# Will this change to a Trainium2 kernel pass its check?

The kernel runs 3 model parts in a row (commandr, nemotron, minicpmd) on the 8 cores of one Trainium2 chip. It is written with Tile and Bass and kept as a source tree under src/, which a build step joins into one file. The check builds it, runs it in the instruction-level simulator with the race detector on, and compares the outputs with a reference. The source before the change passes.

## The change

~~~diff
--- a/src/commandr/layer.py
+++ b/src/commandr/layer.py
@@ -100,14 +100,14 @@
         scatter(2, late)
         norm.sum()
         add_up(k, b, 1, late)
-        filler.fill(4)
+        filler.fill(6)
         flip()
         finish(2, r)
         norm.sum()
         norm.rows()
         r.gather_rows(everyone, mine)
         add_up(k, b, 2, late)
-        filler.fill(4)
+        filler.fill(2)
     k.stream.release(everyone[0:1, 0:16])
 def last_buffers(b):
     i = NEXT_OWN % 2
--- a/src/minicpmd/attention.py
+++ b/src/minicpmd/attention.py
@@ -92,6 +92,8 @@
         k.nc.scalar.activation(out=out, in_=ps[:, :, 0 : HALF * HEADS], func=ACT.Exp, scale=SCALE)
         k.nc.scalar.activation(out=b.pnew[:, s, :], in_=new[:, s, :], func=ACT.Exp, scale=SCALE)
     for s in range(SEQ):
+        if s == SEQ - 1:
+            k.stream.hold()
         ps, view = scores(k, b, s, pairs[s % 2])
         find_max(k, b, s, view, new)
         turn(s + 1)
--- a/src/minicpmd/ffn.py
+++ b/src/minicpmd/ffn.py
@@ -2,6 +2,9 @@
 from src.common.hw import BF, F32, P
 from src.minicpmd.config import B, FF, FT, KT, LAST
 from src.minicpmd.loads import FFN_STEP
+def prepare(k, b):
+    b.hid = k.arena.get("m.hid", [P, FT, B], BF)
+    k.nc.gpsimd.memset(b.hid[0:LAST, FT - 1, :], 0.0)
 def weight(k, part, t, m):
     at = min(m * P, FF - P)
     return k.stream[f"m.{part}.{t // FFN_STEP * FFN_STEP}"][:, t % FFN_STEP, at : at + P]
@@ -21,7 +24,6 @@
         both.append(ps)
     gate, up = both
     t = k.arena.get("m.gate", [P, FT, B], F32)
-    b.hid = k.arena.get("m.hid", [P, FT, B], BF)
     gated.tanh(nc, t[:], gate[:])
     gated.times_gate(nc, t[:], gate[:])
     for rows, m in ((slice(0, P), slice(0, FT - 1)), (slice(LAST, P), slice(FT - 1, FT))):
@@ -30,8 +32,7 @@
     half = KT // 2
     ps = k.arena.bank("mdown", [P, 2, 512], F32, bank)
     for t in range(KT):
-        rows = [slice(0, P)] * (FT - 1) + [slice(LAST, P)]
-        pairs = [(k.stream[f"m.down.{m}"][rows[m], t * P : (t + 1) * P], b.hid[rows[m], m, :]) for m in range(FT)]
+        pairs = [(k.stream[f"m.down.{m}"][:, t * P : (t + 1) * P], b.hid[:, m, :]) for m in range(FT)]
         gemm.accumulate(k, ps[:, t // half, t % half * B : (t % half + 1) * B], pairs)
     k.stream.free(*(f"m.down.{m}" for m in range(FT)))
     k.nc.vector.tensor_copy(out=out.rearrange("p (a f) -> p a f", a=2), in_=ps[:, :, 0 : half * B])
--- a/src/minicpmd/layer.py
+++ b/src/minicpmd/layer.py
@@ -36,6 +36,7 @@
     attention.run(k, b, ((0, 2), 4, 5, (6, 7)), turn)
 def finish(k, b, fills):
     r = mix.open_round(k, b)
+    ffn.prepare(k, b)
     mix.values(k, b, r, 4)
     fills[0]()
     mix.project(k, b, r, 5, fills[1])
--- a/src/minicpmd/loads.py
+++ b/src/minicpmd/loads.py
@@ -1,6 +1,6 @@
 from src.common.hw import P
 from src.common.stream import Load, in_runs, rows_by_tile
-from src.minicpmd.config import D, FF, FT, HC, KT, LAST, LAT, LT, NOPE, OK, OT, QD, ROPE, ST
+from src.minicpmd.config import D, FF, FT, HC, KT, LAT, LT, NOPE, OK, OT, QD, ROPE, ST
 STEP = KT // 10
 FFN_STEP = 2
 ASIDE = {("up", 18): "aside2"}
@@ -38,8 +38,8 @@
             src = rows_by_tile(k.ins[f"minicpmd_w_{part}"], i, i + FFN_STEP)
             res.append(Load(f"m.{part}.{i}", [P, FFN_STEP, FF], parts=in_runs(src, FF // 2), aside=ASIDE.get((part, i))))
     w = k.ins["minicpmd_w_down"]
-    for m in range(FT - 1):
-        res.append(Load(f"m.down.{m}", [P, D], parts=in_runs(w[m * P : (m + 1) * P, :])))
-    parts = [(lambda tile, fill=fill: fill(tile[LAST:P, :]), source) for fill, source in in_runs(w[FF - P + LAST : FF, :])]
-    return res + [Load(f"m.down.{FT - 1}", [P, D], parts=parts)]
+    for m in range(FT):
+        first = min(m * P, FF - P)
+        res.append(Load(f"m.down.{m}", [P, D], parts=in_runs(w[first : first + P, :])))
+    return res
 
--- a/src/minicpmd/mix.py
+++ b/src/minicpmd/mix.py
@@ -28,6 +28,7 @@
     recv = b.parts
     r.gather(recv[:], send[:].rearrange("p j b -> p (j b)"))
     r.close()
+    k.stream.release(recv[0:1, CORES - 1, 0:16])
     fill()
     b.x4 = k.arena.get("m.x4", [P, CORES // 2, OT * B], F32)
     parts = recv[:].rearrange("p (q h) f -> p q h f", h=2)
~~~

## Review

The diff moves the allocation of m.hid into ffn.prepare, called in finish after open_round, and adds stream.hold and stream.release calls. Where in src are hold, release, m.hid and the LAST constant defined and used, and where is filler.fill defined?

~~~text
$ grep -rnE 'def (hold|release|fill|free|get|bank)\b|\.hold\(|\.release\(|m\.hid|\bLAST\b' src
src/nemotron/layer.py:83:    k.stream.release(everyone[0:1, 0:16])
src/nemotron/attention.py:4:LAST = TOKENS - P
src/nemotron/attention.py:31:    unit(k, b, s_banks[1], P, LAST, b.pB, b.soft[:, 1])
src/nemotron/attention.py:34:    low = k.arena.bank("nflip", [P, HEADS, LAST], BF, flip_banks[1])
src/nemotron/attention.py:38:        nc.tensor.transpose(out=up[:, head, P:TOKENS], in_=b.pB[0:LAST, head, 0:P], identity=ident[0:LAST, 0:LAST])
src/nemotron/attention.py:39:        nc.tensor.transpose(out=low[0:LAST, head, :], in_=b.pB[0:LAST, head, P:TOKENS], identity=ident[0:LAST, 0:LAST])
src/nemotron/attention.py:41:    nc.scalar.copy(out=b.pTB[0:LAST, :, :], in_=low[0:LAST, :, :])
src/nemotron/attention.py:48:            nc.tensor.matmul(out[:, P:TOKENS], lhsT=b.v[0:LAST, 1, :], rhs=b.pTB[0:LAST, head, :], start=False, stop=True)
src/nemotron/qkv.py:21:            k.stream.hold()
src/commandr/layer.py:89:        k.stream.hold()
src/commandr/layer.py:111:    k.stream.release(everyone[0:1, 0:16])
src/common/filler.py:17:    def fill(self, us):
src/common/arena.py:26:    def get(self, name, shape, dtype, part=0):
src/common/arena.py:36:    def bank(self, name, shape, dtype, bank):
src/common/stream.py:34:    def free(self, *names):
src/common/stream.py:38:    def hold(self):
src/common/stream.py:40:    def release(self, arrival, ration=None):
src/minicpmd/config.py:16:LAST = 96
src/minicpmd/plan.py:56:            ("m.hid", FT * B * 2, "m.mix", "m.ffn"),
src/minicpmd/ffn.py:3:from src.minicpmd.config import B, FF, FT, KT, LAST
src/minicpmd/ffn.py:24:    b.hid = k.arena.get("m.hid", [P, FT, B], BF)
src/minicpmd/ffn.py:27:    for rows, m in ((slice(0, P), slice(0, FT - 1)), (slice(LAST, P), slice(FT - 1, FT))):
src/minicpmd/ffn.py:33:        rows = [slice(0, P)] * (FT - 1) + [slice(LAST, P)]
src/minicpmd/loads.py:3:from src.minicpmd.config import D, FF, FT, HC, KT, LAST, LAT, LT, NOPE, OK, OT, QD, ROPE, ST
src/minicpmd/loads.py:43:    parts = [(lambda tile, fill=fill: fill(tile[LAST:P, :]), source) for fill, source in in_runs(w[FF - P + LAST : FF, :])]
~~~

The grep placed hold and release at src/common/stream.py:38 and 40, and m.hid in src/minicpmd/plan.py:56 with names m.mix and m.ffn. What do hold and release do to the load queue?

~~~text
$ cat -n src/common/stream.py | sed -n '1,80p'
1	from src.common.hw import BF, F32, P, width
2	class Load:
3	    def __init__(self, name, shape, source=None, parts=None, begin=None, aside=None):
4	        self.name, self.shape = name, shape
5	        self.aside = aside
6	        self.parts = parts or [(lambda tile: tile[:], source)]
7	        self.begin = begin
8	    @property
9	    def bytes(self):
10	        n = width(BF)
11	        for s in self.shape[1:]:
12	            n *= s
13	        return n
14	LANES = {"sync": 16, "scalar": 3, "gpsimd": 6}
15	class Stream:
16	    def __init__(self, k, base, size):
17	        self.k, self.base, self.size = k, base, size
18	        self.queue = []
19	        self.aside = {}
20	        self.live = {}
21	        self.sems = {e: [k.tc.alloc_semaphore(f"load_{e}{i}") for i in range(n)] for e, n in LANES.items()}
22	        self.ration = None
23	        self.gates = {t: k.arena.get(f"k.gate{width(t)}", [1, 16], t) for t in (BF, F32)}
24	    def start(self, tile, parts, engine):
25	        sems = self.sems[engine]
26	        sem = sems.pop(0)
27	        sems.append(sem)
28	        with self.k.tc.tile_critical(name="load", done={(sem, 16 * len(parts)): [tile[:]]}):
29	            for out, source in parts:
30	                getattr(self.k.nc, engine).dma_start(out=out, in_=source).then_inc(sem, 16)
31	    def push(self, loads):
32	        self.queue += loads
33	        self.pump()
34	    def free(self, *names):
35	        for name in names:
36	            del self.live[name]
37	        self.pump()
38	    def hold(self):
39	        self.ration = 0
40	    def release(self, arrival, ration=None):
41	        self.ration = ration
42	        self.k.nc.sync.dma_start(out=self.gates[arrival.dtype][:], in_=arrival)
43	        self.pump()
44	    def open_aside(self, name):
45	        at, size, _, _ = self.k.arena.plan[name]
46	        self.aside[name] = (at - self.base, at - self.base + size)
47	    def room(self, load, nbytes):
48	        at, end = self.aside.get(load.aside, (0, 0))
49	        if at + nbytes <= end:
50	            self.aside[load.aside] = (at + nbytes, end)
51	            return at
52	        gaps, at = [], 0
53	        for first, end in sorted((first, end) for first, end, _ in self.live.values() if first >= 0) + [(self.size, 0)]:
54	            gaps.append((first - at, at))
55	            at = end
56	        return min((gap for gap in gaps if gap[0] >= nbytes), default=(0, None))[1]
57	    def pump(self):
58	        while self.queue and self.ration != 0:
59	            load = self.queue[0]
60	            nbytes = -(-load.bytes // 32) * 32
61	            at = self.room(load, nbytes)
62	            if at is None:
63	                return
64	            self.queue.pop(0)
65	            if self.ration:
66	                self.ration -= 1
67	            tile = self.k.arena.at(load.name, load.shape, BF, self.base + at)
68	            self.live[load.name] = (at, at + nbytes, tile)
69	            if load.begin:
70	                load.begin(tile)
71	                continue
72	            self.start(tile, [(store(tile), source) for store, source in load.parts], "sync")
73	    def __getitem__(self, name):
74	        assert name in self.live, f"{name} is not loaded; the ring holds {sorted(self.live)}"
75	        return self.live[name][2]
76	RUN = 512
77	def in_runs(source, run=RUN):
78	    n = source.shape[-1]
79	    cut = lambda x, i: x[(slice(None),) * (len(x.shape) - 1) + (slice(i, min(n, i + run)),)]
80	    return [(lambda tile, i=i: cut(tile, i), cut(source, i)) for i in range(0, n, run)]
~~~

In stream.py hold sets ration 0 and pump at line 58 then starts nothing until release resets it; line 74 asserts that a named load is live. From plan.py:56 found by the first grep: which phases hold m.hid, and which other tiles share its bytes?

~~~text
$ cat -n src/minicpmd/plan.py | sed -n '1,75p'
1	from src.common.hw import CORES, KB, P
2	from src.common.plan import CONST, LOW, pack
3	from src.minicpmd.config import B, D, FT, HC, HEADS, KT, LAT, LT, OK, OT, ROPE, SEQ, SLOT, ST
4	BUFFERS = {
5	    **pack(
6	        CONST + 9.5,
7	        [
8	            ("m.columns", (2 * KT + LT) * 4, "start", "end"),
9	            ("m.rows", P * 2, "start", "end"),
10	            ("m.turn", P * 2, "start", "end"),
11	            ("m.same", P * 2, "start", "end"),
12	            ("m.angle", 4 * 32, "start", "end"),
13	        ],
14	    ),
15	    **pack(LOW + 65.625, [("m.x", CORES * 96 * 2, "n.up", "m.mix"), ("m.recv", CORES * SLOT * 2, "n.up", "m.attn")]),
16	    **pack(
17	        LOW + 53.25,
18	        [
19	            ("m.sq", KT * B * 2, "n.down", "m.q"),
20	            ("m.h", KT * B * 2, "n.down", "m.q"),
21	            ("m.rstd", B * 4, "n.down", "m.q"),
22	            ("m.qsb", HC * B * 2, "n.down", "m.q"),
23	            ("m.kraw", B * 2, "n.down", "m.q"),
24	            ("m.ln", LT * B * 4, "n.down", "m.q"),
25	            ("m.ukT", LT * HC * P * 2, "n.down", "m.q"),
26	            ("m.send", CORES * SLOT * 2, "n.down", "m.q"),
27	        ],
28	    ),
29	    **pack(LOW, [(f"m.{part}T{i}", ST * width * 2, "m.attn", "m.attn") for i in range(2) for part, width in (("lat", LAT), ("rot", ROPE))]),
30	    **pack(LOW + 18, [("aside2", 6 * KB, "m.attn", "m.ffn")]),
31	    **pack(LOW + 53.25, [("m.pT", SEQ * ST * HEADS * 2, "m.attn", "m.attn")]),
32	    **pack(
33	        LOW + 42,
34	        [
35	            ("m.pnew", SEQ * HEADS * 2, "n.down", "m.attn"),
36	            ("m.top", SEQ * HEADS * 2, "n.down", "m.attn"),
37	            ("m.max", SEQ * 4, "n.down", "m.attn"),
38	            ("m.dg", SEQ * HEADS * 2, "n.down", "m.attn"),
39	            ("m.rinv", 2 * HEADS * 4, "n.down", "m.attn"),
40	            ("m.ctx", LT * HEADS * SEQ * 2, "n.down", "m.mix"),
41	        ],
42	    ),
43	    **pack(LOW + 62.25, [("m.qrot", 4 * SEQ * HEADS * 2, "n.down", "m.attn"), ("m.latrow", SEQ * LAT * 2, "n.down", "m.attn")]),
44	    **pack(
45	        LOW + 52.5,
46	        [
47	            ("m.send2", CORES * OK * SEQ * 2, "m.mix", "m.mix"),
48	            ("m.recv2", CORES * OK * SEQ * 2, "m.mix", "m.mix"),
49	            ("m.send3", OT * B * 2, "m.mix", "m.mix"),
50	            ("m.recv3", CORES * OT * B * 2, "m.mix", "m.mix"),
51	            ("m.x4", KT * B * 4, "m.mix", "m.final"),
52	            ("m.sq4", KT * B * 2, "m.mix", "m.ffn"),
53	            ("m.h4", KT * B * 2, "m.mix", "m.ffn"),
54	            ("m.rstd4", B * 4, "m.mix", "m.ffn"),
55	            ("m.gate", FT * B * 4, "m.mix", "m.ffn"),
56	            ("m.hid", FT * B * 2, "m.mix", "m.ffn"),
57	        ],
58	    ),
59	    **pack(LOW + 42, [("m.send4", KT * B * 2, "m.ffn", "m.final"), ("m.recv4", KT * B * 2, "m.ffn", "m.final"), ("m.mine", KT * B * 2 // CORES, "m.ffn", "m.final"), ("m.sums", KT * B * 2, "m.ffn", "m.final"), ("m.y", KT * B * 2, "m.ffn", "m.final"), ("m.ynat", D * 2, "m.ffn", "m.final")]),
60	}
~~~

Plan lines 44 to 57 pack m.hid last after LOW + 52.5, alive from m.mix to m.ffn; line 43 ends m.latrow at m.attn and line 15 ends m.x at m.mix. Following ffn.prepare from the diff: which rows and columns does the gate product write?

~~~text
$ cat -n src/minicpmd/ffn.py | sed -n '1,45p'
1	from src.common import gated, gemm
2	from src.common.hw import BF, F32, P
3	from src.minicpmd.config import B, FF, FT, KT, LAST
4	from src.minicpmd.loads import FFN_STEP
5	def weight(k, part, t, m):
6	    at = min(m * P, FF - P)
7	    return k.stream[f"m.{part}.{t // FFN_STEP * FFN_STEP}"][:, t % FFN_STEP, at : at + P]
8	def hidden(k, b, h, banks):
9	    nc = k.nc
10	    both = []
11	    for part, bank in zip(("gate", "up"), banks):
12	        ps = k.arena.bank("m" + part, [P, FT, B], F32, bank)
13	        for t in range(KT):
14	            for m in range(FT):
15	                nc.tensor.matmul(
16	                    ps[:, m, :], lhsT=weight(k, part, t, m), rhs=h[:, t, :],
17	                    start=t + m == 0, stop=t == KT - 1 and m == FT - 1, skip_group_check=True,
18	                )
19	            if (t + 1) % FFN_STEP == 0:
20	                k.stream.free(f"m.{part}.{t + 1 - FFN_STEP}")
21	        both.append(ps)
22	    gate, up = both
23	    t = k.arena.get("m.gate", [P, FT, B], F32)
24	    b.hid = k.arena.get("m.hid", [P, FT, B], BF)
25	    gated.tanh(nc, t[:], gate[:])
26	    gated.times_gate(nc, t[:], gate[:])
27	    for rows, m in ((slice(0, P), slice(0, FT - 1)), (slice(LAST, P), slice(FT - 1, FT))):
28	        gated.times_up(nc, b.hid[rows, m, :], t[rows, m, :], up[rows, m, :])
29	def down(k, b, out, bank):
30	    half = KT // 2
31	    ps = k.arena.bank("mdown", [P, 2, 512], F32, bank)
32	    for t in range(KT):
33	        rows = [slice(0, P)] * (FT - 1) + [slice(LAST, P)]
34	        pairs = [(k.stream[f"m.down.{m}"][rows[m], t * P : (t + 1) * P], b.hid[rows[m], m, :]) for m in range(FT)]
35	        gemm.accumulate(k, ps[:, t // half, t % half * B : (t % half + 1) * B], pairs)
36	    k.stream.free(*(f"m.down.{m}" for m in range(FT)))
37	    k.nc.vector.tensor_copy(out=out.rearrange("p (a f) -> p a f", a=2), in_=ps[:, :, 0 : half * B])
~~~

Plan lines 44 to 57 leave open when phase m.mix begins, and finish in the diff calls prepare after open_round. Who sets the phase names m.attn, m.mix and m.ffn, and where in src are finish and attention.run called and the sizes for MiniCPM D defined?

~~~text
$ grep -rnE 'm\.mix"|m\.attn"|m\.ffn"|attn\.finish|layer\.finish|attention\.run|open_round|open_aside|\.finish\(|at_phase|phase|^(B|D|FF|FT|HC|HEADS|KT|LAT|LT|OK|OT|SEQ|SLOT|ST|LOW|CONST|CORES|KB|P)\b.*=' src
src/nemotron/config.py:5:D = 3072
src/nemotron/config.py:6:KT = D // P
src/nemotron/config.py:8:HEADS = 3
src/nemotron/layer.py:26:    norm.finish(bank, mean, rstd, D, EPS)
src/nemotron/layer.py:52:    attention.run(k, b, ((0, 2), (6, 7), 0))
src/nemotron/layer.py:82:    k.stream.open_aside("aside1")
src/schedule.py:26:    k.stream.open_aside("aside0")
src/schedule.py:63:            k.stream.open_aside("aside2")
src/schedule.py:72:    minicpmd.finish(k, m, (turn_second_output, lambda: n_write.send(k, n), lambda: n_write.save(k, n, k.outs[1])))
src/commandr/norm.py:26:    rstd, shift = stats.finish(EPS)
src/commandr/config.py:6:D = 4096
src/commandr/config.py:7:KT = D // P
src/commandr/config.py:8:HEADS = 4
src/commandr/config.py:10:FF = 7168 // CORES
src/commandr/config.py:11:FT = FF // P
src/commandr/plan.py:50:    **pack(LOW + 69, [("c.ynat", TT * OWN * P * 2, "c.sum", "m.attn")]),
src/common/stream.py:44:    def open_aside(self, name):
src/common/plan.py:22:    "m.attn",
src/common/plan.py:23:    "m.mix",
src/common/plan.py:25:    "m.ffn",
src/common/plan.py:30:CONST, LOW, RING, TOP = 0, 12, 87, 207
src/common/hw.py:7:P = 128
src/common/hw.py:8:CORES = 8
src/common/hw.py:9:KB = 1024
src/minicpmd/mix.py:5:def open_round(k, b):
src/minicpmd/config.py:2:B = 32
src/minicpmd/config.py:3:SEQ = B // CORES
src/minicpmd/config.py:4:D = 2560
src/minicpmd/config.py:5:KT = D // P
src/minicpmd/config.py:6:HEADS = 40
src/minicpmd/config.py:7:HC = HEADS // CORES
src/minicpmd/config.py:10:LAT = 256
src/minicpmd/config.py:11:LT = LAT // P
src/minicpmd/config.py:13:ST = PAST // P
src/minicpmd/config.py:14:FF = 6400 // CORES
src/minicpmd/config.py:15:FT = 7
src/minicpmd/config.py:17:OT = 5
src/minicpmd/config.py:18:OK = 10
src/minicpmd/config.py:22:SLOT = K_AT + SEQ
src/minicpmd/layer.py:36:    attention.run(k, b, ((0, 2), 4, 5, (6, 7)), turn)
(65 lines in all)
~~~

In ffn.py lines 24 to 28 hid was allocated after the gate and up matmul passes; the grep showed schedule.py:72 passing turn_second_output as a fill to finish, and commandr/plan.py:50 putting c.ynat at LOW + 69 until m.attn. From schedule.py:72: what do the three fills call?

~~~text
$ cat -n src/schedule.py | sed -n '14,93p'
14	from src.nemotron import write as n_write
15	from src.nemotron.config import NEXT, OWN, TOKENS
16	def run_jobs(jobs):
17	    for _, start, finish in jobs:
18	        start()
19	        finish()
20	def first_layer(k, c, n, m):
21	    def constants():
22	        nemotron.turn_constants(k, n, (7, 5, 6))
23	        minicpmd.turn_constants(k, m, 7)
24	    commandr.project(k, c, constants)
25	    commandr.feed(k, c)
26	    k.stream.open_aside("aside0")
27	    norms.tables(k)
28	    n.x0 = k.arena.get("n.x0", [P, OWN, CORES, TOKENS], BF)
29	    norm = nemotron.column_norm(k, 0)
30	    c.parts = [c_write.Part(k, c, first, end) for first, end in ((0, C_OWN // 2), (C_OWN // 2, C_OWN))]
31	    commandr.hand_over(k, c, n.x0, norm, k.filler, lambda: c.parts[0].flip((7, 6, 3)))
32	    return norm
33	def second_layer(k, c, n, m, norm):
34	    c.parts[0].send()
35	    x = n.x0[:].rearrange("p j r t -> p (j r) t")
36	    nemotron.normalize(k, n, x, norm, "a", 1)
37	    nemotron.take_own(k, n, x)
38	    recv, part = commandr.last_buffers(c)
39	    def last_tiles(r):
40	        k.filler.drain()
41	        r.scatter(recv, part)
42	    def turn_first_output():
43	        commandr.add_up(k, c, 3, commandr.ALL, 6)
44	        c.parts[1].flip((3, 4, 7))
45	    norm = nemotron.column_norm(k, 5)
46	    r = nemotron.attend(k, n, lambda: c.parts[0].save(k.outs[0]), lambda: nemotron.open_middle(k, n, norm, recv))
47	    nemotron.middle(k, n, r, norm, last_tiles, turn_first_output)
48	    m.x = k.arena.get("m.x", [P, CORES, OWN * NEXT], BF)
49	    r = nemotron.open_hand_over(k, n, m.x[:])
50	    nemotron.normalize(k, n, n.x1[:].rearrange("p r j t -> p (r j) t"), norm, "m", 2)
51	    nemotron.feed(k, n)
52	    def add_fillers():
53	        minicpmd.prepare(k, m)
54	        k.filler.add(queries.absorb_weights(k, m, 3) + n_mlp.down_rest(k, n, (7, 6)))
55	    nemotron.hand_over(k, n, r, m.x[:], add_fillers, k.filler.fill)
56	    k.filler.fill(1)
57	def third_layer(k, c, n, m):
58	    def turn_cache(s):
59	        if s == 0:
60	            k.filler.drain()
61	            n_write.scatter(k, n)
62	            c.parts[1].send()
63	            k.stream.open_aside("aside2")
64	        if s == SEQ - 1:
65	            c.parts[1].save(k.outs[0])
66	        if s < SEQ:
67	            run_jobs(cache.flips(k, m, s, (6, 7, 2 * (s % 2), 2 * (s % 2) + 1)))
68	    def turn_second_output():
69	        n_write.add(k, n, (6, 7))
70	        n_write.flip(k, n, 6)
71	    minicpmd.attend(k, m, turn_cache)
72	    minicpmd.finish(k, m, (turn_second_output, lambda: n_write.send(k, n), lambda: n_write.save(k, n, k.outs[1])))
73	def run(tc, ins, outs):
74	    with ExitStack() as stack:
75	        k = setup.context(tc, ins, outs, stack)
76	        c, n, m = setup.start(k)
77	        norm = first_layer(k, c, n, m)
78	        second_layer(k, c, n, m, norm)
79	        third_layer(k, c, n, m)
~~~

The grep showed the phase names m.attn, m.mix and m.ffn in common/plan.py and finish opens with mix.open_round per the diff. From mix.py:5 in the grep: what do open_round, values and project issue, which of it is on gpsimd, and which bytes do they read around prepare and the new release?

~~~text
$ cat -n src/minicpmd/mix.py | sed -n '1,60p'
1	from src.common import gemm
2	from src.common.exchange import Round
3	from src.common.hw import ALU, BF, CORES, F32, P
4	from src.minicpmd.config import B, HEADS, LT, OK, OT, SEQ
5	def open_round(k, b):
6	    b.mixed = k.arena.get("m.recv2", [P, CORES, OK * SEQ], BF)
7	    b.parts = k.arena.get("m.recv3", [P, CORES, OT * B], BF)
8	    return Round(k, [b.mixed[:], b.parts[:]], 2).open()
9	def values(k, b, r, bank):
10	    ps = k.arena.bank("mval", [P, HEADS // 2, 2, SEQ], F32, bank)
11	    w = [k.stream[f"m.uv.{c}"] for c in range(LT)]
12	    for hp in range(HEADS // 2):
13	        gemm.accumulate(k, ps[:, hp, :, :], [(w[c][:, hp * P : (hp + 1) * P], b.ctx[:, c, 2 * hp : 2 * hp + 2, :]) for c in range(LT)])
14	    k.stream.free(*(f"m.uv.{c}" for c in range(LT)))
15	    send = k.arena.get("m.send2", [P, CORES // 2, 2 * OK, SEQ], BF)
16	    for i, rows in enumerate((slice(0, 64), slice(64, P))):
17	        src = ps[rows, :, i, :].unsqueeze(1).to_broadcast([64, CORES // 2, 2 * OK, SEQ])
18	        k.nc.vector.tensor_copy(out=send[rows, :, :, :], in_=src)
19	    r.scatter(b.mixed[:], send[:].rearrange("p a (h k) b -> p (a h) (k b)", h=2))
20	def project(k, b, r, bank, fill):
21	    ps = k.arena.bank("mo", [P, OT, B], F32, bank)
22	    w = k.stream["m.o"]
23	    for j in range(OT):
24	        gemm.accumulate(k, ps[:, j, :], [(w[:, i, j * P : (j + 1) * P], b.mixed[:, :, i * SEQ : (i + 1) * SEQ]) for i in range(OK)])
25	    k.stream.free("m.o")
26	    send = k.arena.get("m.send3", [P, OT, B], BF)
27	    k.nc.vector.tensor_copy(out=send[:], in_=ps[:])
28	    recv = b.parts
29	    r.gather(recv[:], send[:].rearrange("p j b -> p (j b)"))
30	    r.close()
31	    fill()
32	    b.x4 = k.arena.get("m.x4", [P, CORES // 2, OT * B], F32)
33	    parts = recv[:].rearrange("p (q h) f -> p q h f", h=2)
34	    x = b.x[:].rearrange("p r f -> p (r f)")[:, 0 : 4 * OT * B].rearrange("p (q f) -> p q f", q=4)
35	    k.nc.vector.tensor_tensor(out=b.x4[:], in0=parts[:, :, 0, :], in1=parts[:, :, 1, :], op=ALU.add)
36	    k.nc.vector.tensor_tensor(out=b.x4[:], in0=b.x4[:], in1=x, op=ALU.add)
~~~

mix.py lines 11 and 22 read m.uv and m.o before the new release, and schedule.py lines 58 to 67 run cache flips up to s = 3; mix.py shows no gpsimd line itself. From the diff's hold at s == SEQ - 1: which loads are queued, and in which size?

~~~text
$ grep -rnE 'Load\(|k\.stream|in_runs|def |push|for .* in range|^[A-Z_]+ = |c\.finish|arena\.get\("m\.(lat|rot)' src/minicpmd/loads.py
2:from src.common.stream import Load, in_runs, rows_by_tile
4:STEP = KT // 10
5:FFN_STEP = 2
6:ASIDE = {("up", 18): "aside2"}
8:def queries(k):
10:    res = [Load("m.uk", [P, LT, HC * NOPE], k.ins["minicpmd_w_uk"].rearrange("(c p) h e -> p c (h e)", p=P), aside="aside1")]
13:    for i in range(0, KT, STEP):
16:        res.append(Load(f"m.qkv.{i}", [P, STEP * (Q_COLS + KV_COLS)], parts=parts, aside="aside1"))
18:def q_weights(k, t, head):
20:    return k.stream[f"m.qkv.{t // STEP * STEP}"][:, at : at + P]
21:def kv_weights(k, t, first, last):
23:    return k.stream[f"m.qkv.{t // STEP * STEP}"][:, at + first : at + last]
24:def cache(k, s):
28:        res.append(Load(f"m.{part}.{s}", [P, ST * width], parts=in_runs(src)))
30:def mix(k):
32:    uv = [w_uv[:, c].rearrange("p h e -> p (h e)") for c in range(LT)]
33:    return [Load(f"m.uv.{c}", [P, D], parts=in_runs(w)) for c, w in enumerate(uv)] + [Load("m.o", [P, OK, OT * P], rows_by_tile(k.ins["minicpmd_w_o"], 0, OK))]
34:def ffn(k):
37:        for i in range(0, KT, FFN_STEP):
39:            res.append(Load(f"m.{part}.{i}", [P, FFN_STEP, FF], parts=in_runs(src, FF // 2), aside=ASIDE.get((part, i))))
41:    for m in range(FT - 1):
42:        res.append(Load(f"m.down.{m}", [P, D], parts=in_runs(w[m * P : (m + 1) * P, :])))
43:    parts = [(lambda tile, fill=fill: fill(tile[LAST:P, :]), source) for fill, source in in_runs(w[FF - P + LAST : FF, :])]
44:    return res + [Load(f"m.down.{FT - 1}", [P, D], parts=parts)]
~~~

loads.py lines 24 to 44 list cache, mix and ffn loads, but those lines did not show push order or frees, which stay open. The diff's other hunk moves filler time in commandr/layer.py: what stands between both fills, and which banks do flip and finish use?

~~~text
$ cat -n src/commandr/layer.py | sed -n '50,125p'
50	    b.xcol = residual.load(k)
51	    chunks = ffn.steps(k, b, ((2, 3), (0, 1)))
52	    next(chunks)
53	    qkv.rotate(k, b, TT - 1, (4, 5))
54	    next(chunks)
55	    for _ in attention.steps(k, b):
56	        next(chunks)
57	    b.xT = k.arena.get("c.xT", [P, OWN, TOKENS], BF)
58	    residual.flip(k, b.xcol, b.xT, (4, 5, 6))
59	    for _ in chunks:
60	        pass
61	    buffers.make_out(k, b)
62	def add_up(k, b, j, tokens, bank=None):
63	    recv, x, y = b.recv[j % 2][:, :, tokens], b.xT[:, j, tokens], b.yT[:, j, tokens]
64	    if bank is None:
65	        return exchange.fold_aside(k, y, k.arena.get("c.fold", [P, x.shape[1]], F32)[:], recv, x)
66	    ps = exchange.fold(k, bank, recv, [x])
67	    k.nc.scalar.copy(out=y, in_=ps[:])
68	def hand_over(k, b, x_next, norm, filler, flip):
69	    pipe = gemm.Pipe(k, "c_out")
70	    pieces = [out.piece(k, b, pipe, j, (1, 2, 3)) for j in range(NEXT_OWN)]
71	    filler.add(out.piece(k, b, pipe, NEXT_OWN, (4, 5)))
72	    early, late = slice(0, NEXT), slice(NEXT, TOKENS)
73	    def finish(j, r):
74	        add_up(k, b, j, early if j else ALL, 6 if j == NEXT_OWN - 1 else None)
75	        own = b.yT[:, j, early]
76	        wait = r.gather(x_next[:, j, :, :], own, held=j == 0)
77	        norm.square(own)
78	        return wait
79	    def run(jobs):
80	        for _, start, _ in jobs:
81	            start()
82	    mine, everyone = norm.rows_buffers()
83	    def scatter(j, tokens=ALL):
84	        r.scatter(b.recv[j % 2][:, :, tokens], b.part[j % 2][:, :, tokens])
85	    with Round(k, [t[:] for t in b.recv] + [x_next[:], everyone], 8) as r:
86	        run(pieces[0])
87	        scatter(0)
88	        run(pieces[1][:4])
89	        k.stream.hold()
90	        run(pieces[1][4:])
91	        scatter(1)
92	        added = finish(0, r)
93	        run(pieces[2][:3])
94	        norm.sum()
95	        run(pieces[2][3:6])
96	        finish(1, r)
97	        run(pieces[2][6:])
98	        added()
99	        scatter(2, early)
100	        scatter(2, late)
101	        norm.sum()
102	        add_up(k, b, 1, late)
103	        filler.fill(4)
104	        flip()
105	        finish(2, r)
106	        norm.sum()
107	        norm.rows()
108	        r.gather_rows(everyone, mine)
109	        add_up(k, b, 2, late)
110	        filler.fill(4)
111	    k.stream.release(everyone[0:1, 0:16])
112	def last_buffers(b):
113	    i = NEXT_OWN % 2
114	    return b.recv[i][:], b.part[i][:]
~~~

schedule.py:31 passes the shared filler to hand_over, line 54 adds jobs to it, line 55 passes its fill on, and the first grep put fill at common/filler.py:17. How are microseconds turned into jobs?

~~~text
$ grep -rnE 'self\.(jobs|debt|left|us|spare|budget|last|plan|banks|tiles|live|owed|time|open|pending)\b|filler|tile_from|release|def (get|bank|at|fill|drain|add|open|scatter|gather|close|gather_rows)\b|wait_ge|memset' src/common
src/common/filler.py:3:        self.jobs, self.open = [], []
src/common/filler.py:4:    def add(self, jobs):
src/common/filler.py:5:        self.jobs += jobs
src/common/filler.py:7:        for finish in self.open:
src/common/filler.py:9:        self.open = []
src/common/filler.py:12:        us, start, finish = self.jobs.pop(0)
src/common/filler.py:15:            self.open.append(finish)
src/common/filler.py:17:    def fill(self, us):
src/common/filler.py:18:        while us > 0 and self.jobs:
src/common/filler.py:20:    def drain(self, keep=0):
src/common/filler.py:21:        while len(self.jobs) > keep:
src/common/arena.py:18:        self.plan = plan
src/common/arena.py:26:    def get(self, name, shape, dtype, part=0):
src/common/arena.py:27:        at, size, _, _ = self.plan[name]
src/common/arena.py:33:    def at(self, name, shape, dtype, offset):
src/common/arena.py:36:    def bank(self, name, shape, dtype, bank):
src/common/gemm.py:18:            engine.wait_ge(summed, 1)
src/common/stream.py:20:        self.live = {}
src/common/stream.py:36:            del self.live[name]
src/common/stream.py:40:    def release(self, arrival, ration=None):
src/common/stream.py:53:        for first, end in sorted((first, end) for first, end, _ in self.live.values() if first >= 0) + [(self.size, 0)]:
src/common/stream.py:68:            self.live[load.name] = (at, at + nbytes, tile)
src/common/stream.py:74:        assert name in self.live, f"{name} is not loaded; the ring holds {sorted(self.live)}"
src/common/stream.py:75:        return self.live[name][2]
src/common/consts.py:13:        self.k.nc.gpsimd.memset(self.ones[:], 1.0)
src/common/consts.py:15:        self.k.nc.gpsimd.memset(self.ones32[:], 1.0)
src/common/consts.py:21:            self.k.nc.gpsimd.memset(self.columns[value], value)
src/common/consts.py:27:        k.nc.gpsimd.memset(out[:], 0.0)
src/common/consts.py:37:        k.nc.gpsimd.memset(out[:], 0.0)
src/common/rope.py:26:                self.k.nc.gpsimd.memset(wide[:], fill)
src/common/exchange.py:6:    def open(self):
src/common/exchange.py:9:    def close(self):
src/common/exchange.py:13:        return self.open()
src/common/exchange.py:25:    def gather(self, dst, src, held=False):
src/common/exchange.py:27:    def gather_rows(self, dst, src):
src/common/exchange.py:29:    def scatter(self, dst, src):
src/common/norms.py:6:    def add(self, part):
src/common/norms.py:33:        self.k, self.name, self.tiles, self.n, self.done, self.waiting = k, name, tiles, n, 0, []
src/common/norms.py:43:        last = self.done == self.tiles
~~~

Lines 103 and 110 of commandr/layer.py take jobs on banks 4 and 5, while schedule.py:31 gives flip banks 7, 6, 3 and finish(2) calls add_up with bank 6 only at NEXT_OWN - 1. Where is every stream push and free?

~~~text
$ grep -rnE 'stream\.(push|free)|def at\(|tile_at|overlap|assert |PHASES|shape, dtype|loads\.(mix|ffn|cache|queries)|base \+|\.release\(\)|us, start|jobs\.append|NEXT_OWN = |def load_all' src
src/nemotron/mlp.py:45:        k.stream.free(*(f"n.up.{kt - UP_STEP + 1}" for kt in kts if (kt + 1) % UP_STEP == 0))
src/nemotron/mlp.py:56:        k.stream.free("n.o.0", f"n.o.{half}")
src/nemotron/mlp.py:77:                k.stream.free(f"n.down.{core * OUT_COLS}")
src/nemotron/qkv.py:20:            k.stream.free(*(f"n.{part}.{kt // HALF * HALF}" for part in "qkv"))
src/commandr/config.py:14:NEXT_OWN = 3
src/commandr/layer.py:12:    k.stream.push(prompt)
src/commandr/layer.py:28:        k.stream.free(f"c.x{tt}")
src/commandr/ffn.py:33:            k.stream.free(*(f"c.{part}.{c}.{i}" for part in ("gate", "up") for i in (0, KT // 2)))
src/commandr/qkv.py:25:            k.stream.free(*(f"c.{part}.{i}" for part in "qkv"))
src/commandr/out.py:14:            k.stream.free(f"c.o.{c}", f"c.down.{c}")
src/common/filler.py:12:        us, start, finish = self.jobs.pop(0)
src/common/arena.py:8:        assert at % 32 == 0 and 0 <= at and at + size <= SBUF_BYTES, (name, at, size)
src/common/arena.py:9:        assert INDEX[first] <= INDEX[last], name
src/common/arena.py:14:            assert apart, f"{name} and {other} share bytes while both live"
src/common/arena.py:26:    def get(self, name, shape, dtype, part=0):
src/common/arena.py:31:        assert part + need <= size, (name, shape, part + need, size)
src/common/arena.py:32:        return self.at(name, shape, dtype, at + part)
src/common/arena.py:33:    def at(self, name, shape, dtype, offset):
src/common/arena.py:36:    def bank(self, name, shape, dtype, bank):
src/common/arena.py:40:        assert bank * BANK + need <= BANKS * BANK, (name, bank, need)
src/common/stream.py:46:        self.aside[name] = (at - self.base, at - self.base + size)
src/common/stream.py:67:            tile = self.k.arena.at(load.name, load.shape, BF, self.base + at)
src/common/stream.py:74:        assert name in self.live, f"{name} is not loaded; the ring holds {sorted(self.live)}"
src/common/exchange.py:10:        assert self.used == len(self.cc.sems)
src/setup.py:33:    k.stream.push(c_loads.ffn(k) + sum((c_loads.out(k, j) for j in range(C_OWN)), []))
src/setup.py:35:    k.stream.push(queries + n_loads.proj(k) + keys + n_loads.up(k) + n_loads.down(k))
src/setup.py:36:    caches = [m_loads.cache(k, s) for s in range(SEQ)]
src/setup.py:37:    k.stream.push(m_loads.queries(k) + caches[0] + caches[1] + m_loads.mix(k) + caches[2] + caches[3] + m_loads.ffn(k))
src/minicpmd/mix.py:14:    k.stream.free(*(f"m.uv.{c}" for c in range(LT)))
src/minicpmd/mix.py:25:    k.stream.free("m.o")
src/minicpmd/queries.py:19:                k.stream.free("m.uk")
src/minicpmd/queries.py:20:        jobs.append((0.6, start, lambda h=heads, box=box: k.nc.vector.tensor_copy(out=b.ukT[:, h[0] : h[-1] + 1, :, :], in_=box[0][:])))
src/minicpmd/queries.py:31:    k.stream.free(*(f"m.qkv.{i}" for i in range(0, KT, STEP)))
src/minicpmd/attention.py:72:    k.stream.free(f"m.lat.{s}")
src/minicpmd/ffn.py:20:                k.stream.free(f"m.{part}.{t + 1 - FFN_STEP}")
src/minicpmd/ffn.py:36:    k.stream.free(*(f"m.down.{m}" for m in range(FT)))
src/minicpmd/cache.py:19:        jobs.append((0.8, start, lambda: evac.copy(out(), box[0][:])))
src/minicpmd/cache.py:26:        k.stream.free(f"m.rot.{s}")
src/build.py:87:            assert isinstance(n.ctx, ast.Load) and n.lineno == n.end_lineno, f"{at}: not supported"
~~~

The grep of src/common gave gather, gather_rows and scatter at exchange.py:25 to 29, and mix.py:29 and 30 gather into recv then close before the new release. What orders an arrival in recv with a later reader?

~~~text
$ cat -n src/common/exchange.py | sed -n '1,60p'
1	from src.common.hw import ALU, AX, CORES, F32, GROUP, P
2	class Round:
3	    def __init__(self, k, outs, sends):
4	        self.k, self.used = k, 0
5	        self.guard = k.tc.collective(replica_groups=GROUP, shared_outs=list(outs), sems=sends)
6	    def open(self):
7	        self.cc = self.guard.__enter__()
8	        return self
9	    def close(self):
10	        assert self.used == len(self.cc.sems)
11	        self.guard.__exit__(None, None, None)
12	    def __enter__(self):
13	        return self.open()
14	    def __exit__(self, *error):
15	        if error[0]:
16	            return self.guard.__exit__(*error)
17	        self.close()
18	    def _send(self, dst, src, held=False, **form):
19	        sem = self.cc.sems[self.used]
20	        self.used += 1
21	        inc = self.cc.remote_dma_broadcast_einops(dst, src, remote_sem=sem, **form)
22	        if held:
23	            return lambda: self.cc.wait_inc(sem, inc, acquire=[dst], block_collective=True)
24	        self.cc.wait_inc(sem, inc, acquire=[dst])
25	    def gather(self, dst, src, held=False):
26	        return self._send(dst, src, held, repeat="R p f -> S p R f" if len(src.shape) == 2 else "R p j f -> S p R j f")
27	    def gather_rows(self, dst, src):
28	        return self._send(dst, src, repeat="R p f -> S (R p) f")
29	    def scatter(self, dst, src):
30	        return self._send(dst, src, rearrange="R p S f -> S p R f")
31	def fold_aside(k, out, tmp, recv, more):
32	    k.nc.vector.tensor_reduce(out=tmp, in_=recv.rearrange("p r n -> p n r"), axis=AX.X, op=ALU.add)
33	    k.nc.vector.tensor_tensor(out=out, in0=tmp, in1=more, op=ALU.add)
34	def fold(k, bank, recv, more=()):
35	    n = recv.shape[2]
36	    out = k.arena.bank("fold", [P, n], F32, bank)
37	    parts = [recv[:, r, :] for r in range(CORES)] + list(more)
38	    for i, part in enumerate(parts):
39	        k.nc.tensor.matmul(out[:], lhsT=k.consts.ident[:], rhs=part, start=i == 0, stop=i == len(parts) - 1)
40	    return out
~~~

setup.py:37 queues uv and o before caches 2 and 3, so the hold comes after the loads that mix.py:11 and 22 read; exchange.py:21 to 24 gives each round wait the whole dst as acquire. Hazards weighed: m.hid bytes, zeroed rows, held loads, sync blocking, filler count. Does the check accept the change, with the filler job lengths and Tile's wait rules unread?

## Verdict

1. The change zeroes rows 0 to 95 of the last column of m.hid early, loads all rows of m.down.6, holds the load queue from the last attention step until the release in project, and moves filler time.
2. Bytes: plan.py:56 already gives m.hid m.mix to m.ffn. The earlier get stays in that span. The wait on the older tenant, m.qrot (plan.py:43, until m.attn), is likely Tile's; the rule was not read.
3. Values: FF - P is 672, so row 96 of m.down.6 is 768; rows 0 to 95 repeat tile 5. They meet zeroed hid rows, and ffn.py:27-28 writes rows 96 to 127 of the last column. Memset and product cover every row that down reads.
4. Held loads: setup.py:37 queues uv and o before caches 2 and 3 and ffn last. The flips of cache 3 (schedule.py:67) come from turn(s + 1) before the hold, so the loads read by mix.py:11 and 22 are likely live. Release in project lets the pump go on before hidden.
5. Release: the slice is [1, 16], as stream.py:23; exchange.py:24 acquires all of recv. The read of recv in release waits for the peers' gather, which likely needs no later sync transfer.
6. Filler: banks 4 and 5 differ from flip's 7, 6, 3. Both totals are 8, but job lengths and held weights were not read, so this is open.
7. The greatest risk is 4 with 5, a stalled load; it likely comes out clean.

Forecast: passes.

## The check

~~~text
tile_stack_commandr_nemotron_minicpmd.py: 50 modules, 2109 lines
Relative error of output 0 in the simulator: 4.578e-03
Relative error of output 1 in the simulator: 8.293e-03
Relative error of output 2 in the simulator: 8.812e-03
1 passed
~~~

## What the pass rests on

The check answered the question with 1 passed, output 2 at 8.812e-03, so the changed kernel holds. The diff lets down read all 128 rows of hid while ffn.py:29-30 writes rows 96 to 127 in the last column. Without the memset in ffn.prepare, does the check stop on the rows that nothing else wrote?

The memset in ffn.prepare is the writer of rows 0 to 95 in the last column of m.hid; the gate product writes rows 96 to 127 there. The changed down multiplies all 128 rows with m.down.6, whose rows 0 to 95 repeat weights already used by tile 5. Without the memset, the matmul reads bytes that no write through m.hid put there, likely left by m.qrot, so the kernel should fail with a bad read at ffn.down, not with a race.

~~~diff
--- a/src/minicpmd/ffn.py
+++ b/src/minicpmd/ffn.py
@@ -4,7 +4,6 @@
 from src.minicpmd.loads import FFN_STEP
 def prepare(k, b):
     b.hid = k.arena.get("m.hid", [P, FT, B], BF)
-    k.nc.gpsimd.memset(b.hid[0:LAST, FT - 1, :], 0.0)
 def weight(k, part, t, m):
     at = min(m * P, FF - P)
     return k.stream[f"m.{part}.{t // FFN_STEP * FFN_STEP}"][:, t % FFN_STEP, at : at + P]
~~~

Bad read: the simulator should stop at the down matmul in src/minicpmd/ffn.py because rows 0 to 95 of the last m.hid column were last written through another tensor, likely m.qrot, or are uninitialized.

~~~text
tile_stack_commandr_nemotron_minicpmd.py: 50 modules, 2108 lines
E   concourse.bass_interp.WorkerFailure: Worker process crashed during simulation: 1 (exit code 1), 2 (exit code 1), 3 (exit code 1), 4 (exit code 1), 5 (exit code 1), 6 (exit code 1), 7 (exit code 1), 8 (exit code 1)
E   Worker 1 raised RuntimeError: Attempt to read data for sbuf tensor m_hid_475_6605 (id: 286) accessed memory that's potentially conflicting with
E     - m_qrot_368_4665 (debug: Some(OpDebugInfo(OpDebugInfoData { op_name: None, tensorizer_id: None, filename: Some("tile_stack_commandr_nemotron_minicpmd.py"), lineno: Some(207), bass_funcname: Some("common_arena__Arena.at"), kernel_name: Some("test_tile_stack_commandr_nemotron_minicpmd:timed_kernel"), 
E    [len(self.mem_ids) = 304]
E   caused by RuntimeError: in instruction I-7697: OpDebugInfo(OpDebugInfoData { op_name: None, tensorizer_id: None, filename: Some("tile_stack_commandr_nemotron_minicpmd.py"), lineno: Some(646), bass_funcname: Some("common_gemm__accumulate"), kernel_name: Some("test_tile_stack_commandr_nemotron_minicpmd:timed_kernel"), 
E   (The other workers' errors are in this exception's `raised`, and on stderr.)
1 failed
~~~

## Why

In the changed src/minicpmd/ffn.py, down reads all 128 rows of m.hid, while the gate product writes only rows 96 to 127 of the last column. The memset in ffn.prepare zeroes rows 0 to 95 there, so the rows of m.down.6 that repeat weights of tile 5 meet zeros. The changed kernel passed. With just that memset removed, all 8 workers crashed; worker 1 reported gemm's accumulate reading m_hid bytes potentially conflicting with m_qrot. These runs do not isolate the hold and release, the filler shift or the earlier allocation of m.hid.

In the source before the change and in the version that passed, every row of m.hid that down read was written through m.hid first; the run that failed read rows 0 to 95 of the last column without such a write.

Read before the verdict: src/common/stream.py:1-80, src/minicpmd/plan.py:1-75, src/minicpmd/ffn.py:1-45, src/schedule.py:14-93, src/minicpmd/mix.py:1-60, src/commandr/layer.py:50-125, src/common/exchange.py:1-60.
